# Will this change to a Trainium2 kernel pass its check?

The kernel runs 3 model parts in a row (gemma1b, dsv2, olmo1) on the 8 cores of one Trainium2 chip. It is written with Tile and Bass and kept as a source tree under src/, which a build step joins into one file. The check builds it, runs it in the instruction-level simulator with the race detector on, and compares the outputs with a reference. The source before the change passes.

## The change

~~~diff
--- a/src/dsv2/layer.py
+++ b/src/dsv2/layer.py
@@ -7,39 +7,27 @@
     loads = {name: (w, rows(env, name)) for w, name in ((m.wkv, "w_kv"), (m.wq, "w_q"), (m.lift, "w_lift"))}
     loads["w_o"] = pieces(m.wo, rows(env, "w_o"), (1,))
     return loads
-def fold(nc, s, m, c, w, k, freed, pool=False):
+def fold(nc, s, m, c, w, k, freed):
     g = lambda k: gain(c, "dsv2_g_a")[:, k : k + 1]
     if k + G < TILES:
         term = m.wtmp[:, k % 2, : w.shape[2]]
-        line, engine = (s.pool, nc.gpsimd) if pool else (s.act, nc.scalar)
         if k - 2 in freed:
-            engine.wait_ge(s.dve.sem, freed[k - 2])
-        if pool:
-            made = line.up(nc.gpsimd.tensor_scalar(term, w[:, k + G, :], g(k + G), None, ALU.mult))
-        else:
-            made = line.up(nc.scalar.activation(term, w[:, k + G, :], ACT.Copy, scale=g(k + G)))
-        nc.vector.wait_ge(line.sem, made)
+            nc.scalar.wait_ge(s.dve.sem, freed[k - 2])
+        nc.vector.wait_ge(s.act.sem, s.act.up(nc.scalar.activation(term, w[:, k + G, :], ACT.Copy, scale=g(k + G))))
         freed[k] = s.dve.up(nc.vector.scalar_tensor_tensor(w[:, k, :], w[:, k, :], g(k), term, ALU.mult, ALU.add))
     else:
         freed[k] = s.dve.up(nc.vector.tensor_scalar(w[:, k, :], w[:, k, :], g(k), None, ALU.mult))
-def fold_kv(env, m, tiles):
-    freed = {}
-    return (m.wkv, m.wtmp, env.c.gain), lambda s, i: [fold(env.nc, s, m, env.c, m.wkv, k, freed) for k in tiles(i)]
-def fold_q(env, m, tiles):
-    freed, nc = {}, env.nc
-    def work(s, i):
-        ks = tiles(i)
-        for k in ks:
-            fold(nc, s, m, env.c, m.wq, k, freed, pool=k % 2)
-        part = slice(ks[0], ks[-1] + 1)
-        nc.gpsimd.wait_ge(s.dve.sem, freed[ks[-1]])
-        q = m.wq[:, part, :].rearrange("p k (h e) -> p k h e", h=2)[:, :, :, 128:192]
-        s.pool.up(nc.gpsimd.tensor_copy(m.wqr[:, part, :].rearrange("p k (h e) -> p k h e", h=2), q))
-    return (m.wq, m.wqr, m.wtmp, env.c.gain), work
-def pack_kv(env, m):
+def folding(env, m, q, kv):
+    work = lambda w, tiles, freed: lambda s, i: [fold(env.nc, s, m, env.c, w, k, freed) for k in tiles(i)]
+    return (m.wq, m.wkv, m.wtmp, env.c.gain), work(m.wq, q, {}), work(m.wkv, kv, {})
+def pack(env, m):
+    nc = env.nc
     with env.lanes.section("dsv2.pack", [m.wkv, m.wkr]) as s:
         kv = m.wkv[:, :G, 512:576].unsqueeze(2).to_broadcast([128, G, 2, 64])
-        s.pool.up(env.nc.gpsimd.tensor_copy(m.wkr[:].rearrange("p k (r e) -> p k r e", r=2), kv))
+        s.pool.up(nc.gpsimd.tensor_copy(m.wkr[:].rearrange("p k (r e) -> p k r e", r=2), kv))
+    with env.lanes.section("dsv2.pack", [m.wq, m.wqr]) as s:
+        q = m.wq[:, :G, :].rearrange("p k (h e) -> p k h e", h=2)[:, :, :, 128:192]
+        s.pool.up(nc.gpsimd.tensor_copy(m.wqr[:].rearrange("p k (h e) -> p k h e", h=2), q))
 def lift_loads(env, m):
     out = []
     for name, tensors in (("w_gate", (m.gate0, m.gate1)), ("w_up", (m.up0, m.up1))):
--- a/src/dsv2/queries.py
+++ b/src/dsv2/queries.py
@@ -1,12 +1,12 @@
 from src.common import norms
 from src.common.consts import ACT, ALU
 from src.dsv2.config import FOLDED, GEMMA_TILES as G, SCALE, TILES
-ORDER = ((0, 1, 2), (2, 0, 1))
+ORDER = (2, 0, 1)
 def products(env, m, half):
     nc, b = env.nc, env.banks
     y = (m.yall0, m.yall1)[half]
     with env.lanes.section("dsv2.queries", [y, m.wq, m.wqr, *b[:3]]) as s:
-        for n in ORDER[half]:
+        for n in ORDER:
             for j in range(y.shape[2]):
                 k = FOLDED * half + j
                 w = m.wqr[:, k, :] if n == 2 else m.wq[:, k, 192 * n : 192 * n + 128]
--- a/src/gemma1b/ffn.py
+++ b/src/gemma1b/ffn.py
@@ -25,14 +25,14 @@
     with env.lanes.section("gemma.ffn", uses) as s:
         s.warm()
         moving = lambda k: m.hall0[:, :, k, :] if k < SPLIT else m.hall1[:, :, k - SPLIT, :]
-        ready = _lift(nc, s, m, b[0:6], TILES_ROWS, m.hida, moving, 8 * FIRST, SPLIT)
+        ready = _lift(nc, s, m, b[0:6], TILES_ROWS, m.hida, moving, 8 * FIRST, SPLIT, lambda i: other[1](s, i))
         s.release(m.hall0, m.hall1, m.gate, m.up0, m.up1, m.act, *b[:3])
         out = ffn.in_halves(SPLIT, m.parta0, m.parta1)
-        _lower(nc, s, m, b[3:7], range(TILES), m.hida, out, ready, 8 * FIRST, (SPLIT, m.parta0, m.parta1), lambda i: other[1](s, i))
-def lift_piece(env, m, first, last, banks=(0, 1, 2), other=((), None)):
+        _lower(nc, s, m, b[3:7], range(TILES), m.hida, out, ready, 8 * FIRST, (SPLIT, m.parta0, m.parta1), lambda i: other[2](s, i))
+def lift_piece(env, m, first, last, banks=(0, 1, 2)):
     nc, lanes, b = env.nc, env.lanes, [env.banks[i] for i in banks]
-    with lanes.section("gemma.lift", [m.hallc, m.gate, m.up0, m.up1, m.act, m.hidb, *b[: min(3, last - first)], *other[0]]) as s:
-        _lift(nc, s, m, b[0:3], TILES_ROWS[first:last], m.hidb, lambda k: m.hallc[:, :, k, :], 8 * (OWN - FIRST), between=other[1] and (lambda i: other[1](s, i)))
+    with lanes.section("gemma.lift", [m.hallc, m.gate, m.up0, m.up1, m.act, m.hidb, *b[: min(3, last - first)]]) as s:
+        _lift(nc, s, m, b[0:3], TILES_ROWS[first:last], m.hidb, lambda k: m.hallc[:, :, k, :], 8 * (OWN - FIRST))
 def lower_piece(env, m, first, last):
     nc, lanes, b = env.nc, env.lanes, env.banks
     with lanes.section("gemma.lower", [m.hidb, (m.down0, m.down1)[first // SPLIT], (m.down0, m.down1)[(last - 1) // SPLIT], m.partb, *b[3 : 3 + min(3, last - first)]]) as s:
--- a/src/schedule.py
+++ b/src/schedule.py
@@ -90,10 +90,11 @@
     stream.gate()
     down0, down1 = g_layer.lower_loads(env, g)
     more = d_layer.attention_loads(env, d)
-    stream.run((down0, [more["w_kv"]], down1, [more["w_q"]], [more["w_lift"]]))
+    stream.run(([more["w_q"]], down0, [more["w_kv"]], down1, [more["w_lift"]]))
     d_ffn.prepare(env, d.gate0, d.gate1, d.up0)
     d_keys.prepare(env, d)
-    g_ffn.first(env, g, d_layer.fold_kv(env, d, lambda i: [i] if i < 5 else range(5, 9) if i == 8 else []))
+    q, kv = {3: (0, 1), 4: (2, 3), 5: (4, 5), 6: (6, 7, 8)}, {4: (0,), 5: (1,), 6: (2,), 7: (3,), 8: range(4, 9)}
+    g_ffn.first(env, g, d_layer.folding(env, d, lambda i: q.get(i, ()), lambda i: kv.get(i, ())))
 def dsv2_attention(env, d, g, o):
     nc, tc, stream = env.nc, env.tc, env.stream
     lifts = d_layer.lift_loads(env, d)
@@ -104,7 +105,7 @@
         stream.gate()
         more = d_layer.attention_loads(env, d)
         stream.batch(lifts[0])
-        d_layer.pack_kv(env, d)
+        d_layer.pack(env, d)
         g_ffn.lift_piece(env, g, 0, 4)
         nc.scalar.preload_act_table_set(LOG_EXP)
         g_fold.run(env, g, False, d.y0a)
@@ -116,7 +117,7 @@
         stream.gate()
         stream.run((more["w_o"], *([load] for load in lifts[1:3])))
         nc.scalar.preload_act_table_set(GELU)
-        g_ffn.lift_piece(env, g, 4, 7, (3, 4, 0), d_layer.fold_q(env, d, lambda i: ((0, 1, 2), (3, 4, 5), (6, 7, 8))[i]))
+        g_ffn.lift_piece(env, g, 4, 7, banks=(3, 4, 0))
         d_ffn.prepare(env, d.up1)
         d_ffn.prepare_lower(env, d)
         stream.batch(lifts[3])
@@ -127,6 +128,7 @@
         d_queries.products(env, d, 1)
         d_queries.turn(env, d)
         d_keys.run(env, d)
+        stream.run([load] for load in o_layer.loads(env, o)["k"])
     env.nc.gpsimd.tensor_copy(env.c.y0t[:, :, :OWN], d.y0a[:])
     d_scores.run(env, d)
 def dsv2_out(env, d, g, o):
@@ -142,6 +144,8 @@
         r.gather(3, d.h2a[:])
         g_ffn.lower_piece(env, g, 0, 9)
         d_attn_out.run(env, d, True)
+        stream.gate()
+        stream.batch(*d_layer.lower_loads(env, d)[0])
         r.gather(4, d.h2b[:])
         r.scatter(5, g.partb[:])
         stream.arrival(env.lanes, d.hall2b, g.arrived)
@@ -149,14 +153,13 @@
 def dsv2_ffn(env, d, o):
     stream = env.stream
     stream.gate()
-    stream.run(d_layer.lower_loads(env, d))
     more = o_layer.loads(env, o)
-    for loads in (more["k"][:2], more["k"][2:], more["qkv"][:1], more["qkv"][1:], more["v"], more["wo"]):
-        stream.batch(*loads)
+    stream.run((d_layer.lower_loads(env, d)[1], more["qkv"][:1], more["qkv"][1:], more["v"], more["wo"]))
     d_ffn.lift(env, d)
+    o_cache.run(env, o, 0)
+    o_cache.run(env, o, 1, banks=(3, 4, 7))
     d_ffn.pack_more(env, d)
-    d_ffn.lift_piece(env, d, 0, 2)
-    d_ffn.lift_piece(env, d, 2, 4)
+    d_ffn.lift_piece(env, d, 0, 1)
     d_ffn.lower(env, d)
 def tail(env, g, d, o, outs):
     nc, tc = env.nc, env.tc
@@ -164,22 +167,23 @@
     into = [d.sumsa[:], o.hall[:], o.mixall[:], d.sumsb0[:], d.sumsb1[:], o.res[:], y0[:], y1[0][:], y1[1][:], o.rows[:]]
     with Round(tc, into) as r:
         r.scatter(0, d.parta[:])
-        d_ffn.lift_piece(env, d, 4, 6)
+        d_ffn.lift_piece(env, d, 1, 3)
         nc.scalar.preload_act_table_set(LOG_EXP)
         g_fold.start(env, g, True)
         d_fold.first(env, d)
-        o_cache.run(env, o, 0)
+        o_cache.run(env, o, 2)
         o_entry.start(env, o, d.y1t)
-        o_cache.run(env, o, 1, banks=(3, 4, 5))
+        o_cache.run(env, o, 3, banks=(3, 4, 5))
         o_entry.finish(env, o)
         r.gather(1, o.h[:])
         r.scatter(5, d.y1t[:, :, 0:6].rearrange("p (s n) t -> p s n t", s=8))
-        o_cache.run(env, o, 2)
         g_fold.finish(env, g, True, env.c.y0t)
-        o_cache.run(env, o, 3, banks=(3, 4, 5))
+        nc.scalar.preload_act_table_set(SILU)
+        d_ffn.lift_piece(env, d, 3, 6)
         g_output.rows(env, g)
         g_output.own(env, g, y0)
         r.to_rank0(6, g.nat[:48, :], g_output.place(y0))
+        nc.scalar.preload_act_table_set(LOG_EXP)
         d_ffn.lower_piece(env, d, 0, 8)
         r.scatter(3, d.partb0[:])
         on_rank0(tc, lambda: g_output.store(env, y0, outs[0]))
~~~

## Review

The diff moves many calls in src/schedule.py: loads of w_q, the fold, o_layer k loads, lower_loads and o_cache. What surrounds those calls, and in which order do tiles, rounds and stream calls stand there?

~~~text
$ cat -n src/schedule.py | sed -n '70,149p'
70	        setup.fill_queries(nc, env.lanes, env.arena, env.c, t)
71	        setup.mask(nc, env.lanes, env.c, t)
72	        g_queries.run(env, g)
73	        g_scores.run(env, g)
74	        g_entry.residual(env, g)
75	        setup.load_rest(nc, env.ins, env.c, t)
76	        g_mix.run(env, g)
77	        r.scatter(1, g.yhead0[:])
78	        r.scatter(2, g.yhead1[:])
79	        stream.sent(env.lanes)
80	        stream.gate()
81	        stream.run(([lifts[1]], [lifts[2]]))
82	        g_attn_out.run(env, g)
83	        r.gather(3, g.h20[:])
84	        r.gather(4, g.h21[:])
85	        r.gather(5, g.h2c[:])
86	        stream.sent(env.lanes, [g.pause, g.pause, g.pause])
87	        setup.fill_rest(nc, env.lanes, env.arena, env.c, t)
88	def gemma_ffn(env, g, d):
89	    stream = env.stream
90	    stream.gate()
91	    down0, down1 = g_layer.lower_loads(env, g)
92	    more = d_layer.attention_loads(env, d)
93	    stream.run((down0, [more["w_kv"]], down1, [more["w_q"]], [more["w_lift"]]))
94	    d_ffn.prepare(env, d.gate0, d.gate1, d.up0)
95	    d_keys.prepare(env, d)
96	    g_ffn.first(env, g, d_layer.fold_kv(env, d, lambda i: [i] if i < 5 else range(5, 9) if i == 8 else []))
97	def dsv2_attention(env, d, g, o):
98	    nc, tc, stream = env.nc, env.tc, env.stream
99	    lifts = d_layer.lift_loads(env, d)
100	    with Round(tc, [g.sumsa0[:], g.sumsa1[:], d.yall0[:], d.yall1[:], d.latall[:]]) as r:
101	        r.scatter(0, g.parta0[:])
102	        r.scatter(1, g.parta1[:])
103	        stream.sent(env.lanes)
104	        stream.gate()
105	        more = d_layer.attention_loads(env, d)
106	        stream.batch(lifts[0])
107	        d_layer.pack_kv(env, d)
108	        g_ffn.lift_piece(env, g, 0, 4)
109	        nc.scalar.preload_act_table_set(LOG_EXP)
110	        g_fold.run(env, g, False, d.y0a)
111	        r.gather(2, d.y0a[:, :FOLDED, :])
112	        r.gather(3, d.y0a[:, FOLDED:, :])
113	        d_latent.run(env, d)
114	        r.gather(4, d.lat[:])
115	        stream.sent(env.lanes, [g.pause])
116	        stream.gate()
117	        stream.run((more["w_o"], *([load] for load in lifts[1:3])))
118	        nc.scalar.preload_act_table_set(GELU)
119	        g_ffn.lift_piece(env, g, 4, 7, (3, 4, 0), d_layer.fold_q(env, d, lambda i: ((0, 1, 2), (3, 4, 5), (6, 7, 8))[i]))
120	        d_ffn.prepare(env, d.up1)
121	        d_ffn.prepare_lower(env, d)
122	        stream.batch(lifts[3])
123	        nc.scalar.preload_act_table_set(LOG_EXP)
124	        d_queries.squares(env, d)
125	        d_queries.products(env, d, 0)
126	        d_keys.rotary(env, d)
127	        d_queries.products(env, d, 1)
128	        d_queries.turn(env, d)
129	        d_keys.run(env, d)
130	    env.nc.gpsimd.tensor_copy(env.c.y0t[:, :, :OWN], d.y0a[:])
131	    d_scores.run(env, d)
132	def dsv2_out(env, d, g, o):
133	    stream = env.stream
134	    with Round(env.tc, [d.sumsx[:], d.sums0[:], d.sums1[:], d.hall2a[:], d.hall2b[:], g.sumsb[:]]) as r:
135	        d_mix.start(env, d)
136	        r.scatter(0, d.partx[:])
137	        d_mix.products(env, d, 0)
138	        r.scatter(1, d.part0[:])
139	        d_mix.products(env, d, 1)
140	        r.scatter(2, d.part1[:])
141	        d_attn_out.run(env, d, False)
142	        r.gather(3, d.h2a[:])
143	        g_ffn.lower_piece(env, g, 0, 9)
144	        d_attn_out.run(env, d, True)
145	        r.gather(4, d.h2b[:])
146	        r.scatter(5, g.partb[:])
147	        stream.arrival(env.lanes, d.hall2b, g.arrived)
148	        env.nc.scalar.preload_act_table_set(SILU)
149	def dsv2_ffn(env, d, o):
~~~

The lines showed the order inside rounds: in the changed kernel the "k" loads of o_layer follow d_keys.run, and the first lower loads of dsv2 enter dsv2_out. Where are the weight, fold and pack tiles (wk, down, wq, wkv, wqr, wtmp, wkr) placed in memory?

~~~text
$ grep -rnE 'wtmp|wqr|wkr|\bwk[0-9]?\b|down[0-9]|wkv|\bwq\b|prepare_lower|lower_loads|SPLIT *=|FOLDED *=|TILES *=' src
src/olmo1/layer.py:8:        "qkv": [(m.wq, rows("w_q")), (m.wk, rows("w_k")), (m.wv, rows("w_v"))],
src/olmo1/plan.py:5:    "wq": (W + 96000, [128, 16, 256], BF16),
src/olmo1/plan.py:6:    "wk": (W + 104192, [128, 16, 256], BF16),
src/olmo1/token.py:5:    uses = [m.hall, m.wq, m.wk, m.wv, m.qk, m.turned, m.qr, m.vt, m.prod, c.turn64, c.gain, *b[:3]]
src/olmo1/token.py:8:        for i, w in enumerate((m.wq, m.wk, m.wv)):
src/gemma1b/queries.py:6:    uses = [m.xgq, m.sqq, m.wq, m.qprod, m.qraw, m.qsq, m.qt, m.rq, c.ones, c.gain, c.eps, c.csq, b[6], b[1], b[3]]
src/gemma1b/queries.py:12:                last = nc.tensor.matmul(bank[:, :Q], m.wq[:, k, 128 * part : 128 * part + 128], m.xgq[:, k, :], start=k == 0, stop=k == TILES - 1)
src/gemma1b/config.py:1:TOKENS, WIDTH, TILES = 384, 1152, 9
src/gemma1b/config.py:4:SPLIT = 5
src/gemma1b/config.py:8:HIDDEN_TILES = [(m * 128, min(128, HIDDEN - m * 128)) for m in range(7)]
src/gemma1b/layer.py:6:    return (m.wk, runs("w_k")), (m.wq, runs("w_q")), (m.wv, runs("w_v")), (m.wo, rows(env, "w_o"))
src/gemma1b/layer.py:10:def lower_loads(env, m):
src/gemma1b/layer.py:14:    for t, columns in ((m.down0, slice(0, 128 * SPLIT)), (m.down1, slice(128 * SPLIT, WIDTH))):
src/gemma1b/plan.py:3:    "wk": (W, [128, 9, 256], BF16),
src/gemma1b/plan.py:5:    "wq": (W + 9216, [128, 9, 256], BF16),
src/gemma1b/plan.py:10:    "down0": (W + 53184, [128, 7, 640], BF16),
src/gemma1b/plan.py:11:    "down1": (W + 62144, [128, 7, 512], BF16),
src/gemma1b/ffn.py:16:    down = lambda n, k: m.down0[: ROWS[k], k, 128 * n : 128 * n + 128] if n < SPLIT else m.down1[: ROWS[k], k, 128 * (n - SPLIT) : 128 * (n - SPLIT) + 128]
src/gemma1b/ffn.py:24:    uses = [m.hall0, m.hall1, m.gate, m.up0, m.up1, m.down0, m.down1, m.act, m.hida, m.parta0, m.parta1, *b[:7], *other[0]]
src/gemma1b/ffn.py:38:    with lanes.section("gemma.lower", [m.hidb, (m.down0, m.down1)[first // SPLIT], (m.down0, m.down1)[(last - 1) // SPLIT], m.partb, *b[3 : 3 + min(3, last - first)]]) as s:
src/gemma1b/keys.py:7:    uses = [m.xgo, m.sq, m.wk, m.wv, m.kprod, m.kraw, m.ksq, m.krs, m.rs, m.kvo, c.ones, c.gain, c.eps, c.cs1, *b[:4], b[7]]
src/gemma1b/keys.py:14:                last = nc.tensor.matmul(bank[:, :OWN], m.wk[:, k, 128 * part : 128 * part + 128], m.xgo[:, k, :], start=k == 0, stop=k == TILES - 1)
src/schedule.py:52:    wk, wq, wv, wo = g_layer.attention_loads(env, g)
src/schedule.py:55:    for loads in (setup.first_gains(env.ins, t), [wk]):
src/schedule.py:58:    stream.run(([rows[0]], setup.own_angles(env.ins, t, pid), [rows[1]], [wv], [wq], setup.query_angles(env.ins, env.c, t, pid)))
src/schedule.py:91:    down0, down1 = g_layer.lower_loads(env, g)
src/schedule.py:93:    stream.run((down0, [more["w_kv"]], down1, [more["w_q"]], [more["w_lift"]]))
src/schedule.py:121:        d_ffn.prepare_lower(env, d)
src/schedule.py:152:    stream.run(d_layer.lower_loads(env, d))
src/dsv2/latent.py:7:    uses = [m.y0a, m.sq, m.rs, m.wkv, m.wkr, m.lat, m.latg, m.lsq, m.lrs, c.ones, c.gain, c.eps, b[5], b[6], b[7]]
src/dsv2/latent.py:14:                w = m.wkv[:, k, 128 * n : 128 * n + 128] if n < L else m.wkr[:, k, :]
src/dsv2/queries.py:8:    with env.lanes.section("dsv2.queries", [y, m.wq, m.wqr, *b[:3]]) as s:
src/dsv2/queries.py:12:                w = m.wqr[:, k, :] if n == 2 else m.wq[:, k, 192 * n : 192 * n + 128]
src/dsv2/config.py:2:SPLIT = 8
src/dsv2/config.py:3:FOLDED = 5
src/dsv2/config.py:4:GEMMA_TILES = 9
src/dsv2/config.py:6:LATENT_TILES = 4
src/dsv2/layer.py:7:    loads = {name: (w, rows(env, name)) for w, name in ((m.wkv, "w_kv"), (m.wq, "w_q"), (m.lift, "w_lift"))}
src/dsv2/layer.py:13:        term = m.wtmp[:, k % 2, : w.shape[2]]
src/dsv2/layer.py:27:    return (m.wkv, m.wtmp, env.c.gain), lambda s, i: [fold(env.nc, s, m, env.c, m.wkv, k, freed) for k in tiles(i)]
(61 lines in all)
~~~

The cut grep placed the gemma down tiles but showed no dsv2/plan.py lines; their places stay open. The diff hands fold callbacks to g_ffn.first with separate freed tables over the one tile wtmp. Through what do _lift and _lower call them?

~~~text
$ cat -n src/gemma1b/ffn.py | sed -n '1,60p'
1	from src.common import ffn
2	from src.common.consts import ACT
3	from src.gemma1b.config import FIRST, HIDDEN_TILES, LATE, OWN, SPLIT, TILES
4	TILES_ROWS = [(i, rows) for i, (_, rows) in enumerate(HIDDEN_TILES)]
5	AT = [at for at, _ in HIDDEN_TILES]
6	ROWS = [rows for _, rows in HIDDEN_TILES]
7	def _lift(nc, s, m, banks, tiles, hid, moving, columns, split=0, between=None):
8	    return ffn.lift(
9	        nc, s, banks, tiles, TILES,
10	        lambda i, k: m.gate[:, k, AT[i] : AT[i] + ROWS[i]],
11	        lambda i, k: m.up0[:, k, AT[i] : AT[i] + ROWS[i]] if k < LATE else m.up1[:, k - LATE, AT[i] : AT[i] + ROWS[i]],
12	        moving,
13	        ACT.Gelu_apprx_tanh, lambda i: m.act[:, i, :], lambda i: hid[: ROWS[i], i, :], columns, split, between=between,
14	    )
15	def _lower(nc, s, m, banks, outs, hid, out, ready, columns, halves=None, between=None):
16	    down = lambda n, k: m.down0[: ROWS[k], k, 128 * n : 128 * n + 128] if n < SPLIT else m.down1[: ROWS[k], k, 128 * (n - SPLIT) : 128 * (n - SPLIT) + 128]
17	    ffn.lower(
18	        nc, s, banks, outs, len(ROWS), down,
19	        lambda k: hid[: ROWS[k], k, :], ready,
20	        out, columns, lambda bank: bank.rearrange("p (c t) -> p c t", c=8), halves, between,
21	    )
22	def first(env, m, other):
23	    nc, b = env.nc, env.banks
24	    uses = [m.hall0, m.hall1, m.gate, m.up0, m.up1, m.down0, m.down1, m.act, m.hida, m.parta0, m.parta1, *b[:7], *other[0]]
25	    with env.lanes.section("gemma.ffn", uses) as s:
26	        s.warm()
27	        moving = lambda k: m.hall0[:, :, k, :] if k < SPLIT else m.hall1[:, :, k - SPLIT, :]
28	        ready = _lift(nc, s, m, b[0:6], TILES_ROWS, m.hida, moving, 8 * FIRST, SPLIT)
29	        s.release(m.hall0, m.hall1, m.gate, m.up0, m.up1, m.act, *b[:3])
30	        out = ffn.in_halves(SPLIT, m.parta0, m.parta1)
31	        _lower(nc, s, m, b[3:7], range(TILES), m.hida, out, ready, 8 * FIRST, (SPLIT, m.parta0, m.parta1), lambda i: other[1](s, i))
32	def lift_piece(env, m, first, last, banks=(0, 1, 2), other=((), None)):
33	    nc, lanes, b = env.nc, env.lanes, [env.banks[i] for i in banks]
34	    with lanes.section("gemma.lift", [m.hallc, m.gate, m.up0, m.up1, m.act, m.hidb, *b[: min(3, last - first)], *other[0]]) as s:
35	        _lift(nc, s, m, b[0:3], TILES_ROWS[first:last], m.hidb, lambda k: m.hallc[:, :, k, :], 8 * (OWN - FIRST), between=other[1] and (lambda i: other[1](s, i)))
36	def lower_piece(env, m, first, last):
37	    nc, lanes, b = env.nc, env.lanes, env.banks
38	    with lanes.section("gemma.lower", [m.hidb, (m.down0, m.down1)[first // SPLIT], (m.down0, m.down1)[(last - 1) // SPLIT], m.partb, *b[3 : 3 + min(3, last - first)]]) as s:
39	        _lower(nc, s, m, b[3:6], range(first, last), m.hidb, lambda n: m.partb[:, :, n, :], (), 8 * (OWN - FIRST))
~~~

The earlier grep left the places of the dsv2 weight tiles unshown. The diff touches m.wq, m.wqr, m.wkr, m.wtmp and the lower loads of dsv2: at which offsets and sizes does src/dsv2/plan.py, the sister of the plan files that grep listed, set them?

~~~text
$ cat -n src/dsv2/plan.py | sed -n '1,80p'
1	from src.common.arena import BF16, CONST, F32, WEIGHT as W, WORK as A
2	TABLE = {
3	    "wkv": (W + 69312, [128, 16, 576], BF16),
4	    "wq": (W + 87744, [128, 16, 384], BF16),
5	    "wqr": (W + 100032, [128, 9, 128], BF16),
6	    "lift": (W + 104128, [128, 4, 512], BF16),
7	    "wo": (W + 108224, [128, 2, 2048], BF16),
8	    "gate0": (W + 116480, [128, 5568], BF16),
9	    "gate1": (W + 127616, [128, 5568], BF16),
10	    "up0": (W, [128, 5568], BF16),
11	    "up1": (W + 11136, [128, 5568], BF16),
12	    "down0": (W + 22272, [128, 6, 1024], BF16),
13	    "down1": (W + 34560, [128, 6, 1024], BF16),
14	    "wkr": (A + 25152, [128, 9, 128], BF16),
15	    "wtmp": (A + 39712, [128, 2, 576], F32),
16	    "y0a": (CONST + 5536, [128, 9, 32], BF16),
17	    "yall0": (W + 138752, [128, 8, 5, 32], BF16),
18	    "yall1": (W + 141312, [128, 8, 4, 32], BF16),
19	    "sqall": (W + 143360, [128, 9, 256], BF16),
20	    "rsq": (A + 53952, [128, 2], F32),
21	    "xga": (A + 13280, [128, 16, 6], F32),
22	    "xgb": (A + 13664, [128, 16, 26], F32),
23	    "sq": (A + 15328, [128, 9, 32], BF16),
24	    "sqa": (A + 15328, [128, 16, 6], BF16),
25	    "sqb": (A + 15520, [128, 16, 26], BF16),
26	    "lv": (A + 13280, [128, 4, 256], BF16),
27	    "rs": (A + 17376, [128, 32], F32),
28	    "lat": (A + 17504, [128, 5, 32], BF16),
29	    "latg": (A + 17824, [128, 4, 32], F32),
30	    "lsq": (A + 18336, [128, 4, 32], BF16),
31	    "lrs": (A + 18592, [128, 32], F32),
32	    "mixa": (A + 18720, [128, 2, 48], BF16),
33	    "mixb": (A + 18912, [128, 2, 208], BF16),
34	    "latall": (A + 29920, [128, 8, 5, 32], BF16),
35	    "q": (A + 32480, [128, 3, 256], BF16),
36	    "kn": (A + 34016, [128, 2, 256], BF16),
37	    "kr": (A + 16352, [128, 2, 256], BF16),
38	    "v": (A + 36064, [128, 2, 256], BF16),
39	    "t": (A + 47008, [128, 2, 256], F32),
40	    "kt": (A + 20736, [128, 2, 256], F32),
41	    "sm": (W + 146944, [128, 4, 256], F32),
42	    "st": (A + 53888, [128, 16], F32),
43	    "p": (W + 138752, [128, 4, 256], BF16),
44	    "inv": (W + 140800, [128, 2, 256], F32),
45	    "pt": (W + 144896, [128, 2, 2, 256], BF16),
46	    "partx": (A + 37088, [128, 8, 16, 6], BF16),
47	    "part0": (A + 38624, [128, 8, 8, 26], BF16),
48	    "part1": (A + 41952, [128, 8, 8, 26], BF16),
49	    "sumsx": (A + 22848, [128, 8, 16, 6], BF16),
50	    "sums0": (A + 24384, [128, 8, 8, 26], BF16),
51	    "sums1": (A + 27712, [128, 8, 8, 26], BF16),
52	    "x1": (A + 32480, [128, 16, 32], F32),
53	    "h2a": (A + 16352, [128, 16, 6], BF16),
54	    "h2b": (A + 16544, [128, 16, 26], BF16),
55	    "hall2a": (A + 3328, [128, 8, 16, 6], BF16),
56	    "hall2b": (A + 4864, [128, 8, 16, 26], BF16),
57	    "ha": (A + 17504, [128, 16, 48], BF16),
58	    "hb0": (A + 37088, [128, 8, 208], BF16),
59	    "hb1": (A + 40416, [128, 8, 208], BF16),
60	    "act": (A + 34560, [128, 3, 208], F32),
61	    "hida": (A + 19744, [128, 6, 48], BF16),
62	    "hidb": (A, [128, 6, 208], BF16),
63	    "parta": (A + 23232, [128, 8, 16, 6], BF16),
64	    "sumsa": (A + 24768, [128, 8, 16, 6], BF16),
65	    "partb0": (A + 37920, [128, 8, 8, 26], BF16),
66	    "partb1": (A + 41248, [128, 8, 8, 26], BF16),
67	    "sumsb0": (A + 44576, [128, 8, 8, 26], BF16),
68	    "sumsb1": (A + 47904, [128, 8, 8, 26], BF16),
69	    "y1t": (A + 51232, [128, 16, 32], BF16),
70	    "nat0": (A + 23232, [128, 1024], BF16),
71	    "nat1": (A + 20736, [128, 1024], BF16),
72	}
~~~

_lower calls its hook through ffn.lower and _lift through ffn.lift in src/common/ffn.py; what either waits for is not shown yet. src/dsv2/plan.py gave w_kv, wq, wqr and down0 at W + 69312, 87744, 100032 and 22272. The diff issues the olmo k loads right after d_keys.run: which bytes do the olmo tiles take?

~~~text
$ cat -n src/olmo1/plan.py | sed -n '1,60p'
1	from src.common.arena import BF16, F32, WEIGHT as W, WORK as A
2	TABLE = {
3	    **{f"k{i}": (W + 71424 + 6144 * i, [128, 24, 128], BF16) for i in range(4)},
4	    "v": (W + 46848, [128, 96, 128], BF16),
5	    "wq": (W + 96000, [128, 16, 256], BF16),
6	    "wk": (W + 104192, [128, 16, 256], BF16),
7	    "wv": (W + 138752, [128, 16, 256], BF16),
8	    "wo0": (W + 112384, [128, 8, 256], BF16),
9	    "wo1": (W + 146944, [128, 8, 256], BF16),
10	    "mean": (A + 3264, [128, 6], F32),
11	    "cen": (A + 2496, [128, 16, 6], F32),
12	    "cg": (A + 2880, [128, 16, 6], F32),
13	    "sq": (A + 20320, [128, 16, 6], BF16),
14	    "rs": (A + 20704, [128, 8], F32),
15	    "h": (A + 20512, [128, 16, 6], BF16),
16	    "hall": (A + 13280, [128, 8, 16, 6], BF16),
17	    "qk": (A + 14816, [128, 192], BF16),
18	    "turned": (A + 15200, [128, 192], F32),
19	    "qr": (A + 15968, [128, 192], BF16),
20	    "vt": (A + 16352, [128, 96], F32),
21	    "prod": (A + 16736, [128, 96], F32),
22	    "s": (A + 17120, [128, 96], F32),
23	    "st": (A + 17504, [128, 16], F32),
24	    "p": (A + 17568, [128, 128], BF16),
25	    "inv": (A + 17824, [128, 96], F32),
26	    "pt": (A + 18336, [128, 96], BF16),
27	    "new": (A + 18528, [128, 128], F32),
28	    "t": (A + 19040, [128, 96], F32),
29	    "mix": (A + 19424, [128, 2, 48], BF16),
30	    "mixall": (A + 52256, [128, 8, 2, 48], BF16),
31	    "res": (A + 30400, [128, 8, 2, 6], BF16),
32	    "yt": (A + 30592, [128, 96], BF16),
33	    "rows": (A + 7424, [128, 1792], BF16),
34	    "y": (A + 31296, [128, 256], BF16),
35	}
~~~

The fold hooks run inside ffn.lift and ffn.lower, called from src/gemma1b/ffn.py lines 8 and 17. Does anything there make the scalar engine wait on the vector semaphore between the last q term and the first kv term, which both go to wtmp?

~~~text
$ cat -n src/common/ffn.py | sed -n '1,80p'
1	from src.common.consts import ALU
2	def lift(nc, s, banks, tiles, depth, gate, up, moving, act_fn, act, hidden, columns, split=0, tick=None, between=None):
3	    pe, sc, dve = s.pe, s.act, s.dve
4	    ring, counts, fulls = 3 if split else len(banks), [], {}
5	    def products(bank, at, w, m, ks):
6	        for k in ks:
7	            last = nc.tensor.matmul(bank[: w(m, k).shape[-1], at : at + columns], w(m, k), moving(k), start=k == 0, stop=k == depth - 1)
8	        return last
9	    if split:
10	        for ks in (range(split), range(split, depth)):
11	            for i, (m, _) in enumerate(tiles[:ring]):
12	                products(banks[2 * i], 0, gate, m, ks)
13	                last = products(banks[2 * i + 1], 0, up, m, ks)
14	                if ks[-1] == depth - 1:
15	                    fulls[i] = pe.up(last)
16	                elif i == 0 and tick:
17	                    tick()
18	    for i, (m, rows) in enumerate(tiles):
19	        wide = split and i < ring
20	        bank, second = (banks[2 * i], banks[2 * i + 1]) if wide else (banks[i % ring],) * 2
21	        at = 0 if wide else 256
22	        if not wide:
23	            if i >= ring:
24	                nc.tensor.wait_ge(dve.sem, counts[i - ring])
25	            products(bank, 0, gate, m, range(depth))
26	            fulls[i] = pe.up(products(bank, 256, up, m, range(depth)))
27	        if between:
28	            between(i)
29	        nc.scalar.wait_ge(pe.sem, fulls[i])
30	        if i >= ring:
31	            nc.scalar.wait_ge(dve.sem, counts[i - ring])
32	        lit = sc.up(nc.scalar.activation(act(i % ring)[:rows, :columns], bank[:rows, :columns], act_fn))
33	        nc.vector.wait_ge(sc.sem, lit)
34	        counts.append(dve.up(nc.vector.tensor_tensor(hidden(m), act(i % ring)[:rows, :columns], second[:rows, at : at + columns], ALU.mult)))
35	    return counts
36	def lower(nc, s, banks, outs, depth, down, hidden, ready, out, columns, view, halves=None, between=None):
37	    pe, sc, dve = s.pe, s.act, s.dve
38	    ring, freed, last_of = len(banks), [], {}
39	    def product(i, n, k):
40	        return nc.tensor.matmul(banks[i % ring][:, :columns], down(n, k), hidden(k), start=k == 0, stop=k == depth - 1)
41	    early = outs[: ring - 1] if ready else ()
42	    for i, n in enumerate(early):
43	        for k in range(depth - 1):
44	            if i == 0:
45	                nc.tensor.wait_ge(dve.sem, ready[min(max(k, 2), depth - 2)])
46	            product(i, n, k)
47	    for i, n in enumerate(outs):
48	        if i >= ring:
49	            line, count = freed[i - ring]
50	            nc.tensor.wait_ge(line.sem, count)
51	        if i == 0 and ready:
52	            nc.tensor.wait_ge(dve.sem, ready[depth - 1])
53	        for k in range(depth - 1 if i < len(early) else 0, depth):
54	            last = product(i, n, k)
55	        full, bank = pe.up(last), banks[i % ring]
56	        if i % 2:
57	            nc.vector.wait_ge(pe.sem, full)
58	            freed.append((dve, dve.up(nc.vector.tensor_copy(out(n), view(bank[:, :columns])))))
59	        else:
60	            nc.scalar.wait_ge(pe.sem, full)
61	            freed.append((sc, sc.up(nc.scalar.copy(out(n), view(bank[:, :columns])))))
62	        last_of[freed[-1][0]] = freed[-1][1]
63	        if halves and n in (halves[0] - 1, outs[-1]):
64	            for line, count in last_of.items():
65	                s.free(line, count, halves[1] if n < halves[0] else halves[2])
66	        if between:
67	            between(i)
68	def in_halves(split, first, second):
69	    return lambda n: first[:, :, n, :] if n < split else second[:, :, n - split, :]
70	def fold(nc, pe, ident, into, parts, tick=None):
71	    for r in range(8):
72	        last = nc.tensor.matmul(into, ident[:, :], parts(r), start=r == 0, stop=r == 7)
73	        if tick and r == 0:
74	            tick()
75	    return pe.up(last)
~~~

The diff changes stream.run, stream.batch and stream.gate calls in src/schedule.py. How do these methods of src/common/stream.py name queues, wait for freed tiles, and count?

~~~text
$ cat -n src/common/stream.py | sed -n '1,80p'
1	class Stream:
2	    DEPTH = 8
3	    def __init__(self, tc):
4	        self.tc, self.turn = tc, 0
5	        self.sems = [tc.alloc_semaphore(f"stream{i}") for i in range(self.DEPTH)]
6	        self.lines = {name: tc.alloc_semaphore(name) for name in ("pace", "left")}
7	        self.counts, self.last, self.need = dict.fromkeys(self.lines, 0), "pace", None
8	    def tick(self):
9	        self._tick(self.tc.nc.tensor, "pace")
10	    def _tick(self, engine, name):
11	        engine.nop().then_inc(self.lines[name], 1)
12	        self.counts[name] += 1
13	        self.last = name
14	    def sent(self, lanes, pause=()):
15	        with lanes.section("sent", list(pause[:1])) as s:
16	            s.pool.up(self.tc.nc.gpsimd.nop())
17	            for t in pause:
18	                self.tc.nc.gpsimd.wait_ge(s.pool.sem, s.pool.n)
19	                s.pool.up(self.tc.nc.gpsimd.memset(t[:], 0.0))
20	            self._tick(self.tc.nc.gpsimd, "left")
21	    def arrival(self, lanes, tensor, scratch):
22	        with lanes.section("arrival", [tensor, scratch]) as s:
23	            got = s.pool.up(self.tc.nc.gpsimd.tensor_copy(scratch[0:1, 0:1], tensor[0:1, 0, 0, 0:1]))
24	            self.tc.nc.gpsimd.wait_ge(s.pool.sem, got)
25	            self._tick(self.tc.nc.gpsimd, "left")
26	    def gate(self, ahead=False):
27	        name = "pace" if ahead else self.last
28	        self.need = self.lines[name], self.counts[name] + ahead
29	    def batch(self, *loads, queue=None):
30	        queue = queue or self.tc.nc.sync
31	        sem = self.sems[self.turn % self.DEPTH]
32	        loads = list(loads)
33	        tensors = list({id(load[0]): load[0] for load in loads}.values())
34	        with self.tc.tile_critical(name=f"load{self.turn}", done={(sem, 16 * len(loads)): [t[:] for t in tensors]}):
35	            if self.need:
36	                queue.wait_ge(*self.need)
37	                self.need = None
38	            for tensor, source, *dst in loads:
39	                queue.dma_start(dst[0] if dst else tensor[:], source).then_inc(sem, 16)
40	        self.turn += 1
41	    def run(self, batches):
42	        for loads in batches:
43	            self.batch(*loads)
44	def pieces(tensor, source, cuts, dst=None):
45	    dst = tensor[:] if dst is None else dst
46	    edges = [0, *cuts, source.shape[1]]
47	    return [(tensor, source[:, a:z, :], dst[:, a:z, :]) for a, z in zip(edges, edges[1:])]
~~~

After each fold hook, lines 29-34 of ffn.lift put waits on PE, vector and act counts; whether these or the waits of ffn.lower cover wtmp needs counting. Olmo k2 and k3 span wq bytes, and the one explicit wait in Stream.batch is an optional gate. How are placed tiles made, released and guarded?

~~~text
$ grep -rnE '^class |^    def |release|place|critical|overlap' src/common
src/common/arena.py:5:class Arena:
src/common/arena.py:6:    def __init__(self, nc, stack):
src/common/arena.py:12:    def lay(self, prefix, table):
src/common/stream.py:1:class Stream:
src/common/stream.py:3:    def __init__(self, tc):
src/common/stream.py:8:    def tick(self):
src/common/stream.py:10:    def _tick(self, engine, name):
src/common/stream.py:14:    def sent(self, lanes, pause=()):
src/common/stream.py:21:    def arrival(self, lanes, tensor, scratch):
src/common/stream.py:26:    def gate(self, ahead=False):
src/common/stream.py:29:    def batch(self, *loads, queue=None):
src/common/stream.py:34:        with self.tc.tile_critical(name=f"load{self.turn}", done={(sem, 16 * len(loads)): [t[:] for t in tensors]}):
src/common/stream.py:41:    def run(self, batches):
src/common/order.py:2:class Line:
src/common/order.py:3:    def __init__(self, sem):
src/common/order.py:5:    def up(self, ins):
src/common/order.py:9:class Section:
src/common/order.py:10:    def __init__(self, tc, name, sems, uses):
src/common/order.py:14:    def __enter__(self):
src/common/order.py:16:        self.ctx = self.tc.tile_critical(name=self.name, done=self.done)
src/common/order.py:19:    def free(self, line, count, *tensors):
src/common/order.py:22:    def release(self, *tensors):
src/common/order.py:26:    def warm(self):
src/common/order.py:28:    def __exit__(self, *exc):
src/common/order.py:35:class Lanes:
src/common/order.py:37:    def __init__(self, tc):
src/common/order.py:40:    def section(self, name, uses):
src/common/setup.py:23:def place(nc, arena):
src/common/env.py:5:class Env:
src/common/env.py:6:    def __init__(self, tc, ins, stack):
src/common/ffn.py:5:    def products(bank, at, w, m, ks):
src/common/ffn.py:39:    def product(i, n, k):
src/common/exchange.py:4:class Round:
src/common/exchange.py:5:    def __init__(self, tc, into):
src/common/exchange.py:7:    def __enter__(self):
src/common/exchange.py:11:    def __exit__(self, *exc):
src/common/exchange.py:13:    def _send(self, i, mine, **how):
src/common/exchange.py:16:    def gather(self, i, mine, pattern="R p n t -> S p R n t"):
src/common/exchange.py:18:    def scatter(self, i, mine, pattern="R p S n t -> S p R n t"):
src/common/exchange.py:20:    def last_send(self):
(42 lines in all)
~~~

The list showed the classes: Arena.lay places tables, Section wraps a tile_critical with a done table, Round sits in src/common/exchange.py. Which final waits and releases does a Section make, and does it put a barrier that orders wtmp, wq and the loads between sections?

~~~text
$ cat -n src/common/order.py | sed -n '1,60p'
1	ENGINES = ("pe", "act", "dve", "pool")
2	class Line:
3	    def __init__(self, sem):
4	        self.sem, self.n = sem, 0
5	    def up(self, ins):
6	        ins.then_inc(self.sem, 1)
7	        self.n += 1
8	        return self.n
9	class Section:
10	    def __init__(self, tc, name, sems, uses):
11	        self.tc, self.name, self.uses, self.done = tc, name, list(uses), {}
12	        self.lines = {e: Line(sems[e]) for e in ENGINES}
13	        self.early = set()
14	    def __enter__(self):
15	        self.pe, self.act, self.dve, self.pool = (self.lines[e] for e in ENGINES)
16	        self.ctx = self.tc.tile_critical(name=self.name, done=self.done)
17	        self.ctx.__enter__()
18	        return self
19	    def free(self, line, count, *tensors):
20	        self.done.setdefault((line.sem, count), []).extend(t[:] for t in tensors)
21	        self.early |= {id(t) for t in tensors}
22	    def release(self, *tensors):
23	        for line in self.lines.values():
24	            if line.n:
25	                self.free(line, line.n, *tensors)
26	    def warm(self):
27	        self.pool.up(self.tc.nc.gpsimd.nop())
28	    def __exit__(self, *exc):
29	        if exc[0] is None:
30	            last = [t[:] for t in self.uses if id(t) not in self.early]
31	            for line in self.lines.values():
32	                if line.n:
33	                    self.done.setdefault((line.sem, line.n), []).extend(last)
34	        return self.ctx.__exit__(*exc)
35	class Lanes:
36	    RING = 4
37	    def __init__(self, tc):
38	        self.tc, self.turn = tc, 0
39	        self.sets = [{e: tc.alloc_semaphore(f"lane_{e}{i}") for e in ENGINES} for i in range(self.RING)]
40	    def section(self, name, uses):
41	        sems = self.sets[self.turn % self.RING]
42	        self.turn += 1
43	        return Section(self.tc, name, sems, uses)
~~~

src/common/stream.py passes done to tile_critical for each batch. How does the library's tile_critical use done?

~~~text
$ grep -rnE 'def tile_critical|done\b|overlap' lib/concourse
(library or docs, not printed)
~~~

The grep pointed to lib/concourse/tile_rust.pyi line 849 as tile_critical. src/common/order.py lines 28-33 put each used tile not freed early against the last count of each line that counted, and lane semaphores repeat every 4 sections. The moved olmo k loads land on wkv and wq: does the doc let Tile order them, and the reuse of stream and lane semaphores?

~~~text
$ cat -n lib/concourse/tile_rust.pyi | sed -n '846,915p'
(library or docs, not printed)
~~~

The moved k loads fill W + 71424 to 96000 earlier, and the second hidden half of dsv2 keeps hb0 and hb1 at A + 37088 to 43744 through g_fold.finish in the tail. Do gemma tiles placed in src/gemma1b/plan.py lie in either range and get written in between?

~~~text
$ cat -n src/gemma1b/plan.py | sed -n '1,78p'
1	from src.common.arena import BF16, CONST, F32, WEIGHT as W, WORK as A
2	TABLE = {
3	    "wk": (W, [128, 9, 256], BF16),
4	    "wv": (W + 4608, [128, 9, 256], BF16),
5	    "wq": (W + 9216, [128, 9, 256], BF16),
6	    "wo": (W + 13824, [128, 2, 1152], BF16),
7	    "gate": (W + 22080, [128, 9, 864], BF16),
8	    "up0": (W + 37632, [128, 7, 864], BF16),
9	    "up1": (W + 49728, [128, 2, 864], BF16),
10	    "down0": (W + 53184, [128, 7, 640], BF16),
11	    "down1": (W + 62144, [128, 7, 512], BF16),
12	    "xo": (A, [128, 1152], BF16),
13	    "xt": (A + 2304, [128, 9, 48], F32),
14	    "sq": (A + 4032, [128, 9, 48], BF16),
15	    "xg": (A + 4896, [128, 9, 48], F32),
16	    "rs": (A + 49600, [128, 48], F32),
17	    "kprod": (A + 6624, [128, 4, 48], F32),
18	    "ksq": (A + 7392, [128, 2, 48], BF16),
19	    "krs": (A + 7584, [128, 48], F32),
20	    "kvo": (A + 7776, [128, 4, 48], BF16),
21	    "kvall": (A + 8160, [128, 8, 4, 48], BF16),
22	    "xgo": (A + 11232, [128, 9, 48], BF16),
23	    "xq": (W + 69312, [128, 2, 1152], BF16),
24	    "sqq": (W + 73920, [128, 9, 192], BF16),
25	    "xgq": (A + 20544, [128, 9, 192], BF16),
26	    "vt": (A + 47008, [128, 2, 384], BF16),
27	    "v": (A + 43168, [128, 3, 256], BF16),
28	    "qprod": (A + 15168, [128, 4, 192], F32),
29	    "qsq": (A + 18240, [128, 2, 192], BF16),
30	    "rq": (A + 19008, [128, 2], F32),
31	    "rs2": (A + 19072, [128, 48], F32),
32	    "arrived": (A + 19040, [128, 1], BF16),
33	    "pause": (W + 79744, [128, 1024], BF16),
34	    "qt": (A + 19776, [128, 2, 192], BF16),
35	    "sm": (A + 20544, [128, 2, 384], F32),
36	    "p": (A + 23616, [128, 2, 384], BF16),
37	    "inv": (A + 25152, [128, 192], F32),
38	    "qraw": (A + 25920, [128, 2, 192], F32),
39	    "kraw": (A + 27456, [128, 2, 48], F32),
40	    "pt": (A + 28224, [128, 3, 192], BF16),
41	    "st": (A + 29376, [128, 16], F32),
42	    "mix": (A + 29440, [128, 2, 192], BF16),
43	    "yhead0": (A + 15168, [128, 8, 5, 24], BF16),
44	    "yhead1": (A + 17088, [128, 8, 4, 24], BF16),
45	    "ysums0": (A + 49792, [128, 8, 5, 24], BF16),
46	    "ysums1": (A + 51712, [128, 8, 4, 24], BF16),
47	    "t": (A + 30208, [128, 9, 48], F32),
48	    "h20": (A + 31936, [128, 5, 32], BF16),
49	    "h21": (A + 32256, [128, 4, 32], BF16),
50	    "h2c": (A + 32512, [128, 9, 16], BF16),
51	    "x1": (A + 45280, [128, 9, 32], F32),
52	    "x1b": (CONST + 1920, [128, 9, 16], F32),
53	    "hall0": (A + 32800, [128, 8, 5, 32], BF16),
54	    "hall1": (A + 35360, [128, 8, 4, 32], BF16),
55	    "hallc": (A + 37408, [128, 8, 9, 16], BF16),
56	    "act": (A, [128, 3, 256], F32),
57	    "hida": (A + 3072, [128, 7, 256], BF16),
58	    "hidb": (A + 52096, [128, 7, 128], BF16),
59	    "parta0": (A + 6912, [128, 8, 5, 32], BF16),
60	    "parta1": (A + 9472, [128, 8, 4, 32], BF16),
61	    "partb": (A, [128, 8, 9, 16], BF16),
62	    "sumsa0": (A + 20544, [128, 8, 5, 32], BF16),
63	    "sumsa1": (A + 23104, [128, 8, 4, 32], BF16),
64	    "sumsb": (A + 49792, [128, 8, 9, 16], BF16),
65	    "fold": (A + 11520, [128, 9, 32], F32),
66	    "fsq": (A + 12672, [128, 9, 32], BF16),
67	    "nat": (A + 20736, [128, 1152], BF16),
68	}
~~~

The two results gave the gemma places and only the signature of tile_critical, so its treatment of a reused semaphore stays open. In W + 71424 to 96000 gemma has xq, sqq and pause; pause is written at src/schedule.py line 86, before the w_kv load, and passed again at line 115. In A + 37088 to 43744, gemma has the end of hall1, hallc and a part of v. The unread bodies of o_cache and d_ffn.lift_piece stay open. Does the changed kernel pass?

## Verdict

1. The change moves the wq fold into g_ffn.first, packs wqr earlier, loads the olmo k tiles and dsv2 down0 earlier, and reorders o_cache and the dsv2 lift pieces.
2. The two freed tables over wtmp now serve one section. The last q term, k=6, is folded before counts[6] (src/common/ffn.py 27-34). PE waits ready[6] at 51-52, and scalar waits for PE at line 60 with i=0, before the first kv term at i=4. That closes the wtmp point.
3. The k tiles, W + 71424 to 96000, overlap parts of wkv and wq. Both were last seen used by latent and queries, which precede the new loads after line 129. The sections list wkv, wq and wqr (latent.py 7, queries.py 8), and each load is a tile_critical (stream.py 34). That Tile orders the overwrite is likely, not read. pause (W + 79744) is passed at line 115, earlier.
4. down0, W + 22272 to 34560, lies within gemma gate, whose last piece is line 119. The overwrite is likely ordered by the same means.
5. Stream semaphores repeat after 8 batches: k3 reuses the one of lifts[0]. The old order also reused it before d_ffn.lift. Whether Tile orders it was not read; this is the heaviest open risk.
6. hb0 and hb1 live longer in the tail; the gemma fold and nat tiles lie elsewhere. The bodies of o_cache and d_ffn.lift_piece remain unread and open.
Weighed together, the change likely passes.

Forecast: passes.

## The check

~~~text
tile_stack_gemma1b_dsv2_olmo1.py: 48 modules, 1851 lines
Relative error of output 0 in the simulator: 4.981e-03
Relative error of output 1 in the simulator: 6.575e-03
Relative error of output 2 in the simulator: 7.441e-03
1 passed
~~~

## What the pass rests on

The check passed, with relative errors of 4.981e-03, 6.575e-03 and 7.441e-03; nothing printed shows the order of the k loads directly. The queries section lists m.wq for its done table. What do the pages say of a tensor that a tile_critical block touches but its done table omits?

~~~text
$ grep -rnE 'done=|`done`' docs
(library or docs, not printed)
~~~

On the Python side of the library, does tile.py state what done lists must hold and what is raised or assumed for a tensor left out of them?

~~~text
$ grep -rnE 'done=|`done`|done\[|tile_critical.*done' lib/concourse/tile.py
(nothing)
~~~

The first result pointed to docs/trainium-docs/programming-models/02-tile.md lines 118 to 160: values in done count from the entry of a section, and a left-out placed tensor keeps drains; the library search gave no line. What do lines 136 to 165 of that page say of a left-out tensor?

~~~text
$ cat -n docs/trainium-docs/programming-models/02-tile.md | sed -n '136,165p'
(library or docs, not printed)
~~~

The queries section of src/dsv2/queries.py reads wq and wqr; the olmo k loads overwrite a part of wq. Which lines list and read these tiles?

~~~text
$ cat -n src/dsv2/queries.py | sed -n '1,45p'
1	from src.common import norms
2	from src.common.consts import ACT, ALU
3	from src.dsv2.config import FOLDED, GEMMA_TILES as G, SCALE, TILES
4	ORDER = (2, 0, 1)
5	def products(env, m, half):
6	    nc, b = env.nc, env.banks
7	    y = (m.yall0, m.yall1)[half]
8	    with env.lanes.section("dsv2.queries", [y, m.wq, m.wqr, *b[:3]]) as s:
9	        for n in ORDER:
10	            for j in range(y.shape[2]):
11	                k = FOLDED * half + j
12	                w = m.wqr[:, k, :] if n == 2 else m.wq[:, k, 192 * n : 192 * n + 128]
13	                last = nc.tensor.matmul(b[n][:, :256], w, y[:, :, j, :], start=k == 0, stop=k == G - 1)
14	        s.pe.up(last)
15	def squares(env, m):
16	    with env.lanes.section("dsv2.squares", [m.yall0, m.yall1, m.sqall]) as s:
17	        for y, tiles in ((m.yall0, slice(0, FOLDED)), (m.yall1, slice(FOLDED, G))):
18	            s.act.up(norms.squares(env.nc, m.sqall[:, tiles, :].rearrange("p k (c j) -> p c k j", c=8), y[:]))
19	def _roots(env, s, m, bank):
20	    nc, c = env.nc, env.c
21	    for q in range(2):
22	        for k in range(G):
23	            twice = k + G < TILES
24	            last = nc.tensor.matmul(bank[:, q : q + 1], m.sqall[:, k, 128 * q : 128 * q + 128], c.weights2[:, twice : twice + 1], start=k == 0, stop=k == G - 1)
25	    return s.pe.up(last)
26	def turn(env, m):
27	    nc, c, b = env.nc, env.c, env.banks
28	    uses = [m.q, m.t, m.sqall, m.rsq, c.turn32, c.cos2, c.sin2, c.weights2, c.eps, *b[:4], b[7]]
29	    with env.lanes.section("dsv2.turn", uses) as s:
30	        pe, act, dve, pool = s.pe, s.act, s.dve, s.pool
31	        wide, order = (lambda ap: ap.rearrange("p (c j) -> p c j", c=8)), (lambda ap: ap.rearrange("p (j c) -> p c j", c=8))
32	        got = act.up(nc.scalar.activation(m.q[:, 2, :], b[2][:, :256], ACT.Copy, scale=SCALE))
33	        sums = _roots(env, s, m, b[7])
34	        nc.tensor.wait_ge(act.sem, got)
35	        swapped = pe.up(nc.tensor.matmul(b[3][:, :256], c.turn32[:, :], m.q[:, 2, :], start=True, stop=True))
36	        nc.gpsimd.wait_ge(act.sem, got)
37	        with_cos = pool.up(nc.gpsimd.tensor_tensor(wide(m.t[:, 0, :]), wide(m.q[:, 2, :]), order(c.cos2[:]), ALU.mult))
38	        nc.vector.wait_ge(pe.sem, swapped)
39	        t = dve.up(nc.vector.tensor_tensor(wide(m.t[:, 1, :]), wide(b[3][:, :256]), order(c.sin2[:]), ALU.mult))
40	        for n in (0, 1):
41	            act.up(nc.scalar.activation(m.q[:, n, :], b[n][:, :256], ACT.Copy, scale=SCALE))
42	        root = norms.root(nc, s, m.rsq[:], b[7][:, 0:2], c.eps[:, 4:5], (pe, sums), scale=1.0 / 2048)
43	        nc.vector.wait_ge(dve.sem, t)
44	        nc.vector.wait_ge(pool.sem, with_cos)
45	        dve.up(nc.vector.tensor_tensor(m.q[:, 2, :], m.t[:, 0, :], m.t[:, 1, :], ALU.add))
~~~

Lines 5-13 of src/dsv2/queries.py read wq for tiles 5 to 8 in half 1. The place of the k loads in the program likely decides which access comes first. What does the check report if they stand before products of half 1?

The k loads stand after both query products, so the overwrite of wq is the later access in the program. Placed before products of half 1, k3 fills W + 89856 to 96000. Tiles 5 to 8 of wq start at W + 87744 + 5 * 768 = 91584 and end at 94656, within k3. Tile should then order the matmuls after the load, and they should read bytes of the olmo tensor: a bad read, not a data race.

~~~diff
--- a/src/schedule.py
+++ b/src/schedule.py
@@ -125,10 +125,10 @@
         d_queries.squares(env, d)
         d_queries.products(env, d, 0)
         d_keys.rotary(env, d)
+        stream.run([load] for load in o_layer.loads(env, o)["k"])
         d_queries.products(env, d, 1)
         d_queries.turn(env, d)
         d_keys.run(env, d)
-        stream.run([load] for load in o_layer.loads(env, o)["k"])
     env.nc.gpsimd.tensor_copy(env.c.y0t[:, :, :OWN], d.y0a[:])
     d_scores.run(env, d)
 def dsv2_out(env, d, g, o):
~~~

Bad read: the build should succeed, and the run should stop at a matmul in src/dsv2/queries.py line 13 that reads m.wq bytes last written through olmo k3, likely reported as potentially conflicting.

~~~text
tile_stack_gemma1b_dsv2_olmo1.py: 48 modules, 1851 lines
E   concourse.bass_interp.WorkerFailure: Worker process crashed during simulation: 1 (exit code 1), 2 (exit code 1), 3 (exit code 1), 4 (exit code 1), 5 (exit code 1), 6 (exit code 1), 8 (exit code 1)
E   Worker 1 raised RuntimeError: Attempt to read data for sbuf tensor timed_kernel/dsv2_wq_177 (id: 90) accessed memory that's potentially conflicting with
E     - timed_kernel/olmo_k3_248 (debug: Some(OpDebugInfo(OpDebugInfoData { op_name: None, tensorizer_id: None, filename: Some("tile_stack_gemma1b_dsv2_olmo1.py"), lineno: Some(22), bass_funcname: Some("common_arena__Arena.lay"), kernel_name: Some("test_tile_stack_gemma1b_dsv2_olmo1:timed_kernel"), 
E    [len(self.mem_ids) = 205]
E   caused by RuntimeError: in instruction I-1708: OpDebugInfo(OpDebugInfoData { op_name: None, tensorizer_id: None, filename: Some("tile_stack_gemma1b_dsv2_olmo1.py"), lineno: Some(753), bass_funcname: Some("dsv2_queries__products"), kernel_name: Some("test_tile_stack_gemma1b_dsv2_olmo1:timed_kernel"), 
E   (The other workers' errors are in this exception's `raised`, and on stderr.)
1 failed
~~~

## Why

In src/schedule.py the changed kernel loads the olmo k tiles after both d_queries.products calls and d_keys.run. src/olmo1/plan.py places k3 at W + 89856 to 96000, and src/dsv2/plan.py places wq at W + 87744 to 100032, so k3 overwrites part of wq. That order passed. With the four k loads moved before the products of half 1, worker 1 stopped in dsv2_queries__products, reading dsv2_wq memory potentially conflicting with olmo_k3. The runs do not test separately the wtmp handover between the two folds, the reuse of stream semaphores or the longer life of hb0 and hb1. In these runs, loading the olmo k tiles after the last query product that reads wq held, and loading them before the products of half 1 failed.

Read before the verdict: src/schedule.py:70-149, src/gemma1b/ffn.py:1-60, src/dsv2/plan.py:1-80, src/olmo1/plan.py:1-60, src/common/ffn.py:1-80, src/common/stream.py:1-80, src/common/order.py:1-60, lib/concourse/tile_rust.pyi:846-915, src/gemma1b/plan.py:1-78.
